# Will this change to a Trainium2 kernel pass its check?

The kernel runs 3 model parts in a row (whispd, granmoe, helium) on the 8 cores of one Trainium2 chip. It is written with Tile and Bass and kept as a source tree under src/, which a build step joins into one file. The check builds it, runs it in the instruction-level simulator with the race detector on, and compares the outputs with a reference. The source before the change passes.

## The change

~~~diff
--- a/src/common/stream.py
+++ b/src/common/stream.py
@@ -2,7 +2,7 @@
 from src.common import order
 from src.common.dt import nbytes
 RING = 16
-WINDOW = 900 * 1024
+WINDOW = 850_000
 class Load(NamedTuple):
     buf: str
     src: object
@@ -24,7 +24,6 @@
         self.k, self.loads, self.next, self.count = k, list(loads), 0, 0
         self.held = None
         self.sems = [k.tc.alloc_semaphore(f"load{i}") for i in range(RING)]
-        self.issued = []
     def advance(self):
         k = self.k
         while self.next < len(self.loads):
@@ -38,29 +37,24 @@
             if not k.arena.open(one.buf):
                 return
             first = self.next
-            self.next += 1
-            while self.next < len(self.loads) and self.joins(self.loads[first], self.loads[self.next]):
+            while self.next < len(self.loads) and getattr(self.loads[self.next], "buf", None) == one.buf:
                 self.next += 1
             self.issue(self.loads[first:self.next])
-    def joins(self, first, one):
-        return isinstance(one, Load) and one.buf == first.buf and max(first.size, one.size) < 180_000
     def issue(self, parts):
         k, sem = self.k, self.sems[self.count % RING]
         self.count += 1
-        tile, size = k[parts[0].buf], sum(one.size for one in parts)
-        room = self.room(size)
+        tile = k[parts[0].buf]
         with k.tc.tile_critical(name=f"load_{parts[0].buf}", done={(sem, 16 * len(parts)): [tile[:]]}) as section:
-            for one in parts:
+            for n, one in enumerate(parts):
+                self.wait_for_room(sem, parts[:n], one.size)
                 getattr(k.nc, one.queue).dma_start(out=tile[one.part], in_=one.src).then_inc(sem, 16)
-        for earlier in (room, self.held):
-            if earlier is not None:
-                order.after(k, section, earlier, "loads wait for room or for an exchange")
-        self.held = None
-        self.issued.append((size, tile[parts[-1].part]))
-    def room(self, size):
-        for before, place in reversed(self.issued):
-            size += before
+            self.wait_for_room(sem, parts, parts[-1].size)
+        if self.held is not None:
+            order.after(k, section, self.held, "loads wait for the exchange")
+            self.held = None
+    def wait_for_room(self, sem, issued, size):
+        for n in range(len(issued), 0, -1):
+            size += issued[n - 1].size
             if size > WINDOW:
-                sync = self.k.nc.sync
-                return sync.keepalive_nop([sync.lower_ap(place)])
+                return self.k.nc.sync.wait_ge(sem, 16 * n)
 
~~~

## Review

The change rewrites the load issue code in src/common/stream.py: one section per buffer, waits on the section's own semaphore, and a wait inside the section. How does the unchanged file issue loads, and which engine do its waits stand on?

~~~text
$ cat -n src/common/stream.py | sed -n '1,70p'
1	from typing import NamedTuple
2	from src.common import order
3	from src.common.dt import nbytes
4	RING = 16
5	WINDOW = 900 * 1024
6	class Load(NamedTuple):
7	    buf: str
8	    src: object
9	    part: object = slice(None)
10	    queue: str = "sync"
11	    @property
12	    def size(self):
13	        return self.src.shape[0] * nbytes(self.src.shape, self.src.dtype)
14	class Gate(NamedTuple):
15	    mark: str
16	def pieces(one, count):
17	    n = one.src.shape[1] // count
18	    assert n * count == one.src.shape[1], one.buf
19	    for i in range(count):
20	        cut = (slice(None), slice(i * n, (i + 1) * n))
21	        yield one._replace(src=one.src[cut], part=cut)
22	class Stream:
23	    def __init__(self, k, loads):
24	        self.k, self.loads, self.next, self.count = k, list(loads), 0, 0
25	        self.held = None
26	        self.sems = [k.tc.alloc_semaphore(f"load{i}") for i in range(RING)]
27	        self.issued = []
28	    def advance(self):
29	        k = self.k
30	        while self.next < len(self.loads):
31	            one = self.loads[self.next]
32	            if isinstance(one, Gate):
33	                if one.mark not in k.marks:
34	                    return
35	                self.held = k.marks[one.mark]
36	                self.next += 1
37	                continue
38	            if not k.arena.open(one.buf):
39	                return
40	            first = self.next
41	            self.next += 1
42	            while self.next < len(self.loads) and self.joins(self.loads[first], self.loads[self.next]):
43	                self.next += 1
44	            self.issue(self.loads[first:self.next])
45	    def joins(self, first, one):
46	        return isinstance(one, Load) and one.buf == first.buf and max(first.size, one.size) < 180_000
47	    def issue(self, parts):
48	        k, sem = self.k, self.sems[self.count % RING]
49	        self.count += 1
50	        tile, size = k[parts[0].buf], sum(one.size for one in parts)
51	        room = self.room(size)
52	        with k.tc.tile_critical(name=f"load_{parts[0].buf}", done={(sem, 16 * len(parts)): [tile[:]]}) as section:
53	            for one in parts:
54	                getattr(k.nc, one.queue).dma_start(out=tile[one.part], in_=one.src).then_inc(sem, 16)
55	        for earlier in (room, self.held):
56	            if earlier is not None:
57	                order.after(k, section, earlier, "loads wait for room or for an exchange")
58	        self.held = None
59	        self.issued.append((size, tile[parts[-1].part]))
60	    def room(self, size):
61	        for before, place in reversed(self.issued):
62	            size += before
63	            if size > WINDOW:
64	                sync = self.k.nc.sync
65	                return sync.keepalive_nop([sync.lower_ap(place)])
~~~

The unchanged file groups loads of one buffer only below 180,000 bytes, and its room wait is a keepalive on the sync engine outside the section. Hazards to examine: a semaphore count reached by increments of a later part, a blocked sync queue, and reuse of a ring semaphore. Which lines of src construct loads, gates and pieces, and who calls advance?

~~~text
$ grep -rnE 'Load\(|Gate\(|pieces\(|Stream\(|advance\(|\.held|\.issued|queue=' src
src/schedule.py:29:    yield Gate("helium")
src/schedule.py:35:    k.stream = stream.Stream(k, loads(k))
src/schedule.py:122:        k.stream.advance()
src/schedule.py:147:    k.stream.advance()
src/common/ctx.py:13:        self.stream.advance()
src/common/stream.py:6:class Load(NamedTuple):
src/common/stream.py:14:class Gate(NamedTuple):
src/common/stream.py:16:def pieces(one, count):
src/common/stream.py:25:        self.held = None
src/common/stream.py:27:        self.issued = []
src/common/stream.py:28:    def advance(self):
src/common/stream.py:35:                self.held = k.marks[one.mark]
src/common/stream.py:55:        for earlier in (room, self.held):
src/common/stream.py:58:        self.held = None
src/common/stream.py:59:        self.issued.append((size, tile[parts[-1].part]))
src/common/stream.py:61:        for before, place in reversed(self.issued):
src/common/vectors.py:35:            yield Load(group.name + "_b", src[:].rearrange("(p c) -> p c", p=P), (slice(None), slice(at, at + v.tiles)))
src/common/vectors.py:37:            yield Load(group.name + "_b", src[:].rearrange("(r c) -> r c", c=P), slice(at, at + v.tiles))
src/common/vectors.py:39:            yield Load(group.name + "_b", src[:].rearrange("(r c) -> r c", r=1), slice(i, i + 1))
src/whispd/loads.py:9:    return Load(f"b{name}_row", k.ins[f"whispd_b_{name}"][:].rearrange("(r c) -> r c", r=1))
src/whispd/loads.py:12:    first = Load(f"w{name}A", w.rearrange("(g j) n -> j g n", j=COLS)[:128])
src/whispd/loads.py:14:    return first, [Load(f"w{name}B", third[h, 128:], slice(64 * h, 64 * h + 64)) for h in range(2)]
src/whispd/loads.py:19:    yield Load("x2", x[:2 * LOW, :].rearrange("(i t) d -> t i d", i=2), slice(0, LOW))
src/whispd/loads.py:20:    yield Load("x2", x[2 * LOW:, :].rearrange("(i t) d -> t i d", i=2), slice(LOW, HALF), "scalar")
src/whispd/loads.py:21:    yield from (one._replace(queue="scalar") for one in vectors.loads(k, inward))
src/whispd/loads.py:22:    yield Load("wq", wide(w["q"]))
src/whispd/loads.py:23:    yield Load("wk", wide(w["k"]))
src/whispd/loads.py:25:    yield Load("wv", wide(w["v"]))
src/whispd/loads.py:27:    yield from pieces(Load("mem0", mem[:, :3, :]), 3)
src/whispd/loads.py:28:    yield Load("wck", wide(w["ck"]))
src/whispd/loads.py:29:    yield from pieces(Load("mem1", mem[:, 3:, :]), 3)
src/whispd/loads.py:32:    yield from pieces(heads(k, "o")[0], 4)
src/whispd/loads.py:39:    yield Load("wcv", wide(k.ins["whispd_w_cv"]))
src/whispd/loads.py:40:    yield Load("wcq", rows(k.ins["whispd_w_cq"]))
src/whispd/loads.py:42:    yield from (*pieces(first, 4), *third)
src/whispd/loads.py:44:        yield from pieces(Load(f"w{n}", rows(k.ins[f"whispd_w_{n}"])), 6)
src/granmoe/loads.py:6:            yield Gate(part[1:-1])
src/granmoe/loads.py:9:        yield from pieces(Load("w" + part, src), 4)
src/granmoe/loads.py:11:    yield Load("gates", k.ins["granmoe_gates"][:, :])
src/helium/loads.py:4:        yield Load("trig", k.ins[f"helium_{n}"][:, :], slice(i, i + 1))
(42 lines in all)
~~~

The list shows loads in whispd, granmoe, helium and vectors, and advance called from src/schedule.py lines 122 and 147 and src/common/ctx.py line 13. Which whispd buffers have several parts, and on which queues?

~~~text
$ cat -n src/whispd/loads.py | sed -n '1,60p'
1	from src.common import vectors
2	from src.common.stream import Load, pieces
3	from src.whispd.config import COLS, HALF, KT, LOW, VECTORS
4	def wide(w):
5	    return w[:, :].rearrange("(p c) n -> p c n", c=KT)
6	def rows(w):
7	    return w[:, :].rearrange("(k p) n -> p k n", p=128)
8	def row(k, name):
9	    return Load(f"b{name}_row", k.ins[f"whispd_b_{name}"][:].rearrange("(r c) -> r c", r=1))
10	def heads(k, name):
11	    w = k.ins[f"whispd_w_{name}"][:, :]
12	    first = Load(f"w{name}A", w.rearrange("(g j) n -> j g n", j=COLS)[:128])
13	    third = w.rearrange("(i h j) n -> h j i n", h=2, j=COLS)
14	    return first, [Load(f"w{name}B", third[h, 128:], slice(64 * h, 64 * h + 64)) for h in range(2)]
15	def loads(k):
16	    w = {n: k.ins[f"whispd_w_{n}"] for n in ("q", "k", "v", "ck")}
17	    x, mem = k.ins["whispd_x"], rows(k.ins["whispd_mem"])
18	    inward, qk, _ = VECTORS
19	    yield Load("x2", x[:2 * LOW, :].rearrange("(i t) d -> t i d", i=2), slice(0, LOW))
20	    yield Load("x2", x[2 * LOW:, :].rearrange("(i t) d -> t i d", i=2), slice(LOW, HALF), "scalar")
21	    yield from (one._replace(queue="scalar") for one in vectors.loads(k, inward))
22	    yield Load("wq", wide(w["q"]))
23	    yield Load("wk", wide(w["k"]))
24	    yield from vectors.loads(k, qk)
25	    yield Load("wv", wide(w["v"]))
26	    yield row(k, "v")
27	    yield from pieces(Load("mem0", mem[:, :3, :]), 3)
28	    yield Load("wck", wide(w["ck"]))
29	    yield from pieces(Load("mem1", mem[:, 3:, :]), 3)
30	    yield row(k, "cv")
31	    yield row(k, "o")
32	    yield from pieces(heads(k, "o")[0], 4)
33	def small(k):
34	    yield from vectors.loads(k, VECTORS[2])
35	    yield row(k, "co")
36	    yield row(k, "down")._replace(buf="x_2b", part=slice(HALF, HALF + 1))
37	def second(k):
38	    yield from heads(k, "o")[1]
39	    yield Load("wcv", wide(k.ins["whispd_w_cv"]))
40	    yield Load("wcq", rows(k.ins["whispd_w_cq"]))
41	    first, third = heads(k, "co")
42	    yield from (*pieces(first, 4), *third)
43	    for n in ("up", "down"):
44	        yield from pieces(Load(f"w{n}", rows(k.ins[f"whispd_w_{n}"])), 6)
~~~

The pieces of mem0, mem1, woA, wcoA, wup and wdown follow each other, so the new code puts each run in one section; x2 mixes the sync and scalar queues in two parts. The sizes decide at which count the new wait stands. The unchanged stream.py line 3 imports nbytes from src/common/dt.py: what does it multiply?

~~~text
$ cat -n src/common/dt.py | sed -n '1,40p'
1	from concourse import mybir
2	F32 = mybir.dt.float32
3	BF16 = mybir.dt.bfloat16
4	ACT = mybir.ActivationFunctionType
5	ALU = mybir.AluOpType
6	X = mybir.AxisListType.X
7	XY = mybir.AxisListType.XY
8	CORES = 8
9	GROUP = [list(range(CORES))]
10	P = 128
11	def nbytes(shape, dtype):
12	    n = mybir.dt.size(dtype)
13	    for d in shape[1:]:
14	        n *= d
15	    return n
~~~

nbytes in src/common/dt.py lines 11 to 15 multiplies the element size by all dimensions but the first, so Load.size is the whole load in bytes. The semaphore hazard turns on how a wait at a count below the total of increments in flight is treated. Which pages in docs speak of increments on a semaphore, of races, or of critical sections?

~~~text
$ grep -rnE '[Rr]ace|then_inc|wait_ge|tile_critical' docs
(library or docs, not printed)
~~~

The docs grep pointed to a section on critical sections in the Tile page. The sizes of the loads equal the sizes of their tiles where a buffer is filled wholly. Which shape and type does the buffer declaration of woA have?

~~~text
$ grep -rnE 'Buf\(|\b(KT|FT|D|DT|FF|MODEL|HEADS|COLS|KEYS|PAST) = |, .* = [0-9]' src
src/common/ids.py:10:    return [Buf("place", (P, 2), F32, first, last)]
src/common/arena.py:5:class Buf(NamedTuple):
src/common/consts.py:7:        Buf("ident", (P, P), BF16, first, last),
src/common/consts.py:8:        Buf("minus_ident", (P, P), BF16, first, last),
src/common/consts.py:9:        Buf("ones", (P, P), BF16, first, last),
src/common/consts.py:10:        Buf("zeros", (P, 512), BF16, first, last),
src/common/consts.py:11:        Buf("eps", (P, 2), F32, first, last),
src/common/consts.py:12:        Buf("mark", (1, 16), F32, first, last),
src/common/consts.py:13:        Buf("head_of", (P, 2), F32, first, last),
src/common/vectors.py:28:        yield Buf(g.name + "_b", g.staged, BF16, first, last)
src/common/vectors.py:29:        yield Buf(g.name, (P, g.columns), F32, first, last)
src/whispd/config.py:3:T, D, S, HID = 192, 768, 1536, 3072
src/whispd/config.py:6:GROUPS, HEADS, E = 4, 3, 64
src/whispd/config.py:7:COLS = HEADS * E
src/whispd/config.py:8:KT = D // 128
src/whispd/config.py:11:FF = HID // GROUPS
src/whispd/plan.py:5:    Buf("x2", (HALF, 2, D), BF16, "w_in", "w_out1"),
src/whispd/plan.py:6:    Buf("h1", (HALF, 2, D), BF16, "w_in", "w_qkv"),
src/whispd/plan.py:7:    Buf("h1T", (128, KT, 2 * HALF), BF16, "w_in", "w_self"),
src/whispd/plan.py:8:    *[Buf(n, (128, KT, COLS), BF16, "w_in", {"wv": "w_self"}.get(n, "w_qkv")) for n in ("wq", "wk", "wv")],
src/whispd/plan.py:9:    Buf("bv_row", (1, COLS), BF16, "w_in", "w_self"),
src/whispd/plan.py:10:    Buf("bcv_all", (HALF, COLS), F32, "w_self", "w_cross"),
src/whispd/plan.py:11:    Buf("q01", (128, 2, HALF), BF16, "w_qkv", "w_self"),
src/whispd/plan.py:12:    Buf("q2", (64, HALF), BF16, "w_qkv", "w_self"),
src/whispd/plan.py:13:    Buf("kA", (128, 2 * HALF), BF16, "w_qkv", "w_self"),
src/whispd/plan.py:14:    Buf("kB", (64, 2 * HALF), BF16, "w_qkv", "w_self"),
src/whispd/plan.py:15:    Buf("v1", (HALF, 2, HEADS, E + 1), BF16, "w_in", "w_self"),
src/whispd/plan.py:16:    *[Buf(n, (HALF, 2, HALF), BF16, "w_in", "w_self") for n in ("mask", "maskT")],
src/whispd/plan.py:17:    Buf("diag1", (HALF, 3, HALF), BF16, "w_self", "w_self"),
src/whispd/plan.py:18:    Buf("pT1", (HALF, 6, 128), BF16, "w_in", "w_self"),
src/whispd/plan.py:19:    Buf("mixn1", (HALF, COLS), BF16, "w_self", "w_self"),
src/whispd/plan.py:20:    Buf("mix1", (128, 2, HALF), BF16, "w_in", "w_out1"),
src/whispd/plan.py:21:    Buf("rx1", (128, GROUPS + GROUPS // 2, HALF), BF16, "w_in", "w_out1"),
src/whispd/plan.py:22:    Buf("woA", (128, 4, D), BF16, "w_in", "w_out1"),
src/whispd/plan.py:23:    Buf("woB", (128, 2, D), BF16, "w_in", "w_out1"),
src/whispd/plan.py:24:    *[Buf(n, (1, D), BF16, "w_in", "w_down") for n in ("bo_row", "bco_row")],
src/whispd/plan.py:25:    Buf("quarter_eye", (HALF + 1, HALF), BF16, "w_in", "w_down"),
src/whispd/plan.py:26:    Buf("x_1", (HALF, D), F32, "w_out1", "w_out2"),
src/whispd/plan.py:27:    Buf("h2", (HALF, D), BF16, "w_out1", "w_out1"),
src/whispd/plan.py:28:    Buf("h2T", (128, KT, HALF), BF16, "w_out1", "w_cq"),
(126 lines in all)
~~~

The plan gives woA as 128 by 4 by 768 in BF16 and load pieces split it in 4. That makes 196,608 bytes a piece, 128 x 768 x 2. What does the Tile page's section on critical sections say of waits inside a section and of DMA increments?

~~~text
$ cat -n docs/trainium-docs/programming-models/02-tile.md | sed -n '108,170p'
(library or docs, not printed)
~~~

The Tile page leaves the order of the body's instructions against each other to the kernel and says that Tile catches few mistakes there. Where do docs describe a DMA whose increments arrive from its 16 engines, or the completion order of DMAs on one queue?

~~~text
$ grep -rnE 'SemaphoreRace|[Ss]emaphore race|complete out of order|completion order|(in order|FIFO|out of order|out-of-order).{0,80}(DMA|queue|ring)|(DMA|queue|ring)s?.{0,80}(in order|FIFO|out of order|out-of-order)|[+]16|increments? .{0,30}16' docs
(library or docs, not printed)
~~~

The grep pointed to the DMA engines page, lines 97, 131 and 425. Another open part is which sections reach a wait. The grep of src showed src/whispd/plan.py cut off at line 28. Which shapes do the later whispd buffers with several parts have?

~~~text
$ cat -n src/whispd/plan.py | sed -n '20,70p'
20	    Buf("mix1", (128, 2, HALF), BF16, "w_in", "w_out1"),
21	    Buf("rx1", (128, GROUPS + GROUPS // 2, HALF), BF16, "w_in", "w_out1"),
22	    Buf("woA", (128, 4, D), BF16, "w_in", "w_out1"),
23	    Buf("woB", (128, 2, D), BF16, "w_in", "w_out1"),
24	    *[Buf(n, (1, D), BF16, "w_in", "w_down") for n in ("bo_row", "bco_row")],
25	    Buf("quarter_eye", (HALF + 1, HALF), BF16, "w_in", "w_down"),
26	    Buf("x_1", (HALF, D), F32, "w_out1", "w_out2"),
27	    Buf("h2", (HALF, D), BF16, "w_out1", "w_out1"),
28	    Buf("h2T", (128, KT, HALF), BF16, "w_out1", "w_cq"),
29	    *[Buf(n, (128, KT, COLS), BF16, "w_in", {"wcq": "w_cq", "wck": "w_out1", "wcv": "w_cross"}[n]) for n in ("wcq", "wck", "wcv")],
30	    Buf("bcv_row", (1, COLS), BF16, "w_in", "w_self"),
31	    *[Buf(f"mem{i}", (128, 3, D), BF16, "w_in", "w_mix1") for i in range(2)],
32	    Buf("memT", (128, KT, S // 2), BF16, "w_in", "w_cross"),
33	    *[Buf(f"{n}{i}", (rows, S // 2), BF16, "w_in", "w_cross") for n, rows in (("ckA", 128), ("ckB", 64)) for i in range(2)],
34	    *[Buf(f"cv{i}", (128, 6, HEADS, E + 1), BF16, "w_in", "w_cross") for i in range(2)],
35	    Buf("cq01", (128, 2, HALF), BF16, "w_cq", "w_cross"),
36	    Buf("cq2", (64, HALF), BF16, "w_cq", "w_cross"),
37	    Buf("diag2", (HALF, 3, HALF), BF16, "w_cross", "w_cross"),
38	    Buf("pT2", (128, 36, 128), BF16, "w_mix1", "w_cross"),
39	    Buf("mixn2", (HALF, COLS), BF16, "w_cross", "w_cross"),
40	    Buf("mix2", (128, 2, HALF), BF16, "w_in", "w_out2"),
41	    Buf("rx2", (128, GROUPS + GROUPS // 2, HALF), BF16, "w_in", "w_out2"),
42	    Buf("wcoA", (128, 4, D), BF16, "w_in", "w_out2"),
43	    Buf("wcoB", (128, 2, D), BF16, "w_in", "w_out2"),
44	    Buf("x_2", (HALF, D), F32, "w_out2", "w_down"),
45	    Buf("x_2b", (HALF + 1, D), BF16, "w_in", "w_down"),
46	    Buf("h3", (HALF, D), BF16, "w_out2", "w_out2"),
47	    Buf("h3T", (128, KT, HALF), BF16, "w_out2", "w_up"),
48	    Buf("wup", (128, KT, D), BF16, "w_in", "w_up"),
49	    Buf("wdown", (128, KT, D), BF16, "w_in", "w_down"),
50	    Buf("hidT", (128, KT, HALF), BF16, "w_up", "w_down"),
51	    Buf("part", (128, KT, LOW), BF16, "w_mix2", "g_in"),
52	    Buf("partb", (128, KT, HALF - LOW), BF16, "w_mix2", "g_mix"),
53	    Buf("y0Tb", (128, KT, 64), BF16, "g_mix", "g_mix"),
54	    Buf("y0", (128, D), BF16, "g_mix", "g_mix"),
55	    Buf("y0b", (64, D), BF16, "g_mix", "g_mix"),
56	    Buf("rx3", (128, 8, KT * LOW), BF16, "w_mix2", "g_in"),
57	    Buf("rx3b", (128, 8, KT * (HALF - LOW)), BF16, "w_mix2", "g_mix"),
58	]
~~~

wup and wdown are 128 by 6 by 768 in the plan, in 6 pieces each. What does the DMA engines page say of several DMAs in flight on one semaphore and a wait below their total?

~~~text
$ grep -rnE '(two|several|many|multiple|both|earlier|first|second|next|later|another) (DMA|transfer|load)s?.{0,120}(semaphore|wait_ge|then_inc)|(same|one|shared?|single) semaphore|(in.flight|outstanding).{0,80}sem' docs/trainium-docs/engines/05-dma-engines.md
(library or docs, not printed)
~~~

The grep pointed to line 152 of the DMA engines page: a wait below the sum of two DMAs in flight can pass before the first has landed. How does that passage end, and does it name the simulator's report?

~~~text
$ cat -n docs/trainium-docs/engines/05-dma-engines.md | sed -n '148,156p'
(library or docs, not printed)
~~~

The page's line 152 did not name the simulator's report in the part shown, but says a shared count can fill from a later DMA. The hazards examined were that count, a blocked sync queue, ring reuse and the two-queue x2. Does the check report a semaphore race on the waits inside the wider sections?

## Verdict

1. The change puts all consecutive parts of a buffer in one section on one semaphore and, where the sum passes the window, waits at 16*n between and after them. Before, stream.py line 46 gave pieces of 180,000 bytes or more separate sections, paced by a keepalive on an earlier tile (lines 60 to 65).
2. woA: a piece is 128*768*2 = 196,608 bytes. After four pieces the sum starts at 196,608; four additions give 983,040 > 850,000 at n = 1. Sync waits for 16 while four DMAs, worth 64, may be in flight.
3. wup repeats this before its part 5: the same sum, n = 1, four issued.
4. 05-dma-engines.md line 152: increments of a later DMA can fill such a count. This weighs most: the wait has no unique set of increments. That the detector refuses it is likely, not read.
5. Data: done stays 16*len(parts), the full count, so readers are covered. With `done=`, the Tile page says, an instruction of the body waits for earlier work on the tensors that it accesses.
6. Blocking: each new wait needs DMAs already issued in its section. Ring reuse: line 157 of the Tile page holds increments until the previous section's count. x2 totals 196,608 + 98,304, below the window, so it gets no wait. The order of other sync work was not opened and stays open, with less weight.

Forecast: semaphore race.

## The check

~~~text
tile_stack_whispd_granmoe_helium.py: 48 modules, 1563 lines
E   concourse.bass_interp.WorkerRaceCondition: Worker process crashed during simulation: 1 (exit code 1), 2 (exit code 1), 3 (exit code 1), 4 (exit code 1), 5 (exit code 1), 6 (exit code 1), 7 (exit code 1), 8 (exit code 1)
E   Worker 1 raised bass_rust.SemaphoreRace: SP (I-3354) waits for semaphore $113 load12 >= 16, which can be met by SP (I-183) (incremented it to 16) and also by SP (I-186) (incremented it to 64): on hardware the wait may pass after either.
E   (The other workers' errors are in this exception's `raised`, and on stderr.)
1 failed
~~~

## Finding the cause

The check stopped with a SemaphoreRace: SP waits for load12 >= 16, which I-183 and I-186 can both meet, the latter raising it to 64. By yielded order woA is group 12 counted from 0. Does check.log name the same instructions on the other cores, and any other error?

~~~text
$ grep -rnE 'SemaphoreRace|load_w|RuntimeError|deadlock|Warning' check.log
29:bass_rust.SemaphoreRace: SP (I-3354) waits for semaphore $113 load12 >= 16, which can be met by SP (I-183) (incremented it to 16) and also by SP (I-186) (incremented it to 64): on hardware the wait may pass after either.
43:bass_rust.SemaphoreRace: SP (I-3354) waits for semaphore $113 load12 >= 16, which can be met by SP (I-183) (incremented it to 16) and also by SP (I-186) (incremented it to 64): on hardware the wait may pass after either.
57:bass_rust.SemaphoreRace: SP (I-3354) waits for semaphore $113 load12 >= 16, which can be met by SP (I-183) (incremented it to 16) and also by SP (I-186) (incremented it to 64): on hardware the wait may pass after either.
71:bass_rust.SemaphoreRace: SP (I-3354) waits for semaphore $113 load12 >= 16, which can be met by SP (I-183) (incremented it to 16) and also by SP (I-186) (incremented it to 64): on hardware the wait may pass after either.
85:bass_rust.SemaphoreRace: SP (I-3354) waits for semaphore $113 load12 >= 16, which can be met by SP (I-183) (incremented it to 16) and also by SP (I-186) (incremented it to 64): on hardware the wait may pass after either.
99:bass_rust.SemaphoreRace: SP (I-3354) waits for semaphore $113 load12 >= 16, which can be met by SP (I-183) (incremented it to 16) and also by SP (I-186) (incremented it to 64): on hardware the wait may pass after either.
113:bass_rust.SemaphoreRace: SP (I-3354) waits for semaphore $113 load12 >= 16, which can be met by SP (I-183) (incremented it to 16) and also by SP (I-186) (incremented it to 64): on hardware the wait may pass after either.
127:bass_rust.SemaphoreRace: SP (I-3354) waits for semaphore $113 load12 >= 16, which can be met by SP (I-183) (incremented it to 16) and also by SP (I-186) (incremented it to 64): on hardware the wait may pass after either.
142:E   Worker 1 raised bass_rust.SemaphoreRace: SP (I-3354) waits for semaphore $113 load12 >= 16, which can be met by SP (I-183) (incremented it to 16) and also by SP (I-186) (incremented it to 64): on hardware the wait may pass after either.
~~~

The count of the group before woA depends on the vector loads being one buffer per group, as src/common/vectors.py line 28 names them. Which parts does each group yield, if a semaphore for each part is to fit in the ring of 16?

~~~text
$ cat -n src/common/vectors.py | sed -n '1,60p'
1	from typing import NamedTuple
2	from src.common.arena import Buf
3	from src.common.dt import BF16, F32, P
4	from src.common.stream import Load
5	class Vec(NamedTuple):
6	    name: str
7	    size: int
8	    major: str = "p"
9	    @property
10	    def tiles(self):
11	        return -(-self.size // P)
12	class Group(NamedTuple):
13	    name: str
14	    vecs: tuple
15	    @property
16	    def major(self):
17	        return self.vecs[0].major
18	    @property
19	    def columns(self):
20	        return sum(v.tiles for v in self.vecs)
21	    @property
22	    def staged(self):
23	        if self.major == "p":
24	            return (P, self.columns)
25	        return (self.columns, P) if self.major == "c" else (len(self.vecs), self.vecs[0].size)
26	def bufs(groups, first, last):
27	    for g in groups:
28	        yield Buf(g.name + "_b", g.staged, BF16, first, last)
29	        yield Buf(g.name, (P, g.columns), F32, first, last)
30	def loads(k, group):
31	    at = 0
32	    for i, v in enumerate(group.vecs):
33	        src = k.ins[v.name]
34	        if v.major == "p":
35	            yield Load(group.name + "_b", src[:].rearrange("(p c) -> p c", p=P), (slice(None), slice(at, at + v.tiles)))
36	        elif v.major == "c":
37	            yield Load(group.name + "_b", src[:].rearrange("(r c) -> r c", c=P), slice(at, at + v.tiles))
38	        else:
39	            yield Load(group.name + "_b", src[:].rearrange("(r c) -> r c", r=1), slice(i, i + 1))
40	        at += v.tiles
41	class Vectors:
42	    def __init__(self, k, groups):
43	        self.k, self.at = k, {}
44	        for g in groups:
45	            at = 0
46	            for i, v in enumerate(g.vecs):
47	                self.at[v.name] = (g.name, i, len(g.vecs)) if g.major == "r" else (g.name, at, 1)
48	                at += v.tiles
49	    def widen(self, group, bank=None):
50	        nc, b, out = self.k.nc, self.k[group.name + "_b"], self.k[group.name]
51	        if group.major == "p":
52	            nc.gpsimd.tensor_copy(out[:], b[:])
53	            return
54	        n, width = b.shape
55	        ident = self.k["ident"][:n, :n]
56	        t = self.k.banks.tile(bank, (P, group.columns), BF16, "vec_t")
57	        tiles = [(slice(0, min(P, width - at)), slice(at // P * n, at // P * n + n), at) for at in range(0, width, P)]
58	        for rows, cols, at in tiles:
59	            nc.tensor.transpose(t[rows, cols], b[:, at:at + rows.stop], ident)
60	        for rows, cols, _ in tiles:
~~~

check.log shows the same message from eight reports and no other kernel error. src/common/vectors.py yields one load for each vector, and wup and wdown have 6 parts each, so a semaphore for each of those parts fits the ring of 16. Does the kernel pass when each part signals its own ring semaphore?

The message names SP's wait I-3354 for load12 >= 16, which I-183 (raising it to 16) and I-186 (raising it to 64) can both meet. The yielded order of the loads makes woA group 12, counted from 0: x2, vec_in, wq, wk, vec_qk, wv, bv_row, mem0, wck, mem1, bcv_row, bo_row, woA. Its four pieces of 196,608 bytes now share one semaphore. The added call wait_for_room(sem, parts, parts[-1].size) sums 5 * 196,608 = 983,040 > 850,000 at n = 1 and so waits for 16 with four DMAs issued. Increments of the fourth can fill that count before the first has landed. The line that set it off is the added wait_ge(sem, 16 * n) on a semaphore shared by the parts.

~~~diff
--- a/src/common/stream.py
+++ b/src/common/stream.py
@@ -41,20 +41,22 @@
                 self.next += 1
             self.issue(self.loads[first:self.next])
     def issue(self, parts):
-        k, sem = self.k, self.sems[self.count % RING]
-        self.count += 1
+        k = self.k
+        sems = [self.sems[(self.count + n) % RING] for n in range(len(parts))]
+        assert len(parts) <= RING
+        self.count += len(parts)
         tile = k[parts[0].buf]
-        with k.tc.tile_critical(name=f"load_{parts[0].buf}", done={(sem, 16 * len(parts)): [tile[:]]}) as section:
+        with k.tc.tile_critical(name=f"load_{parts[0].buf}", done={(sem, 16): [tile[:]] for sem in sems}) as section:
             for n, one in enumerate(parts):
-                self.wait_for_room(sem, parts[:n], one.size)
-                getattr(k.nc, one.queue).dma_start(out=tile[one.part], in_=one.src).then_inc(sem, 16)
-            self.wait_for_room(sem, parts, parts[-1].size)
+                self.wait_for_room(sems, parts[:n], one.size)
+                getattr(k.nc, one.queue).dma_start(out=tile[one.part], in_=one.src).then_inc(sems[n], 16)
+            self.wait_for_room(sems, parts, parts[-1].size)
         if self.held is not None:
             order.after(k, section, self.held, "loads wait for the exchange")
             self.held = None
-    def wait_for_room(self, sem, issued, size):
+    def wait_for_room(self, sems, issued, size):
         for n in range(len(issued), 0, -1):
             size += issued[n - 1].size
             if size > WINDOW:
-                return self.k.nc.sync.wait_ge(sem, 16 * n)
+                return self.k.nc.sync.wait_ge(sems[n - 1], 16)
 
~~~

The kernel likely passes: each wait inside a section names a semaphore that one DMA of the section increments, so no second increment can meet it, and the tile is finished when all keys are reached. The remaining risk is reuse of a ring semaphore after 16 parts, which Tile should order.

~~~text
tile_stack_whispd_granmoe_helium.py: 48 modules, 1565 lines
Relative error of output 0 in the simulator: 4.915e-03
Relative error of output 1 in the simulator: 5.109e-03
Relative error of output 2 in the simulator: 6.053e-03
1 passed
~~~

The fix was run again with one part left out at a time (lines of the changed kernel):
- src/common/stream.py:44: needed; without it: E   NameError: name 'sems' is not defined
- src/common/stream.py:47: needed; without it: E   NameError: name 'sem' is not defined
- src/common/stream.py:49: needed; without it: E   NameError: name 'sem' is not defined
- src/common/stream.py:55: needed; without it: E   NameError: name 'sems' is not defined
- src/common/stream.py:59: needed; without it: E   NameError: name 'sem' is not defined

## Why

In src/common/stream.py the changed issue puts all consecutive parts of a buffer on one semaphore, and wait_for_room has SP wait for 16 * n of it. By the order of the loads, load12 likely belongs to woA, with four pieces of 196,608 bytes; after the fourth, 5 * 196,608 = 983,040 exceeds 850,000 at n = 1, so SP waits for 16 with four loads issued. The check raised SemaphoreRace: load12 >= 16 can be met by I-183 (to 16) and by I-186 (to 64). With a ring semaphore for each part and the wait for 16 on the chosen part's own, the check passed.

In these runs, a wait inside a load section for part of the count that several issued loads add to one semaphore failed.

Read before the verdict: src/common/stream.py:1-70, src/whispd/loads.py:1-60, src/common/dt.py:1-40, docs/trainium-docs/programming-models/02-tile.md:108-170, src/whispd/plan.py:20-70, docs/trainium-docs/engines/05-dma-engines.md:148-156.
